# Will this change to a Trainium2 kernel pass its check?

The kernel runs 3 model parts in a row (vitl, musicgen, llama1b) on the 8 cores of one Trainium2 chip. It is written with Tile and Bass and kept as a source tree under src/, which a build step joins into one file. The check builds it, runs it in the instruction-level simulator with the race detector on, and compares the outputs with a reference. The source before the change passes.

## The change

~~~diff
--- a/src/common/stream.py
+++ b/src/common/stream.py
@@ -5,6 +5,8 @@
 class Weight:
     def __init__(self, step):
         self.step, self.pieces = step, []
+    def piece(self, kt):
+        return self.pieces[kt // self.step]
     def at(self, kt):
         return self.pieces[kt // self.step][:, kt % self.step, :]
 class Stream:
--- /dev/null
+++ b/src/llama1b/combine.py
@@ -0,0 +1,16 @@
+from src.common.dims import ACT, ALU, KT
+from src.common.order import whole
+from src.common.vectors import vec
+from src.llama1b.config import L
+def run(k, tiles):
+    nc, (scaled, added) = k.nc, k.s_heads[2:]
+    weights = {name: k.stream.w[L + name] for name, _ in tiles}
+    pieces = {id(p): p for name, kt in tiles for p in (weights[name].piece(kt), weights[name].piece(KT + kt))}
+    done = {(scaled, len(tiles)): whole(k.cols[1]), (added, len(tiles)): whole(k.cols[1], *pieces.values())}
+    with k.tc.tile_critical(name="llama_combine", done=done):
+        for n, (name, kt) in enumerate(tiles):
+            first, second = weights[name].at(kt), weights[name].at(KT + kt)
+            nc.scalar.activation(second, second, ACT.Identity, scale=vec(k, L + "g_m", KT + kt)).then_inc(scaled, 1)
+            nc.vector.wait_ge(scaled, n + 1)
+            nc.vector.scalar_tensor_tensor(first, first, vec(k, L + "g_m", kt), second, ALU.mult, ALU.add).then_inc(added, 1)
+
--- a/src/llama1b/gate_up.py
+++ b/src/llama1b/gate_up.py
@@ -1,27 +1,23 @@
 from src.common import exchange, warm
 from src.common.dims import ACT, ALU, KT, P
 from src.common.order import whole
-from src.common.vectors import vec
 from src.llama1b.config import EPS, L, PAIRS, ROWS, SENDERS
 def run(k):
-    nc, w, (gain, square, total, mean, root, copied) = k.nc, k.stream.w, k.s_attend[:6]
-    mm, scaled, silu, hid = k.s_attend[6:]
-    gates, ups = w[L + "w_gate"], w[L + "w_up"]
+    nc, w, (square, total, mean, root, copied) = k.nc, k.stream.w, k.s_attend[:5]
+    mm, scaled, silu, hid = k.s_attend[5:9]
+    weights = w[L + "w_gate"], w[L + "w_up"]
     tokens = lambda kt: k.uAll[kt // 4][:, :SENDERS, kt % 4, :]
-    order = [kt for c in range(2) for half in range(2) for kt in range(KT * half + 4 * c, KT * half + 4 * c + 4)]
-    split = lambda a: a.rearrange("p (r t) -> p r t", r=SENDERS)
-    sums = k.banks.f(3)[:ROWS, :ROWS]
+    used = [p for x in weights for p in x.pieces[: KT // x.step]]
+    sums = k.banks.f(3)[:ROWS, 0:1]
     pair = lambda g: k.banks.f(4 + g % 2)[:, : 4 * ROWS].rearrange("p (i t) -> p i t", i=4)
-    done = {(gain, 2 * KT): whole(k.cols[1]), (square, 2): [], (total, 2): whole(k.usq, k.ones, k.ones32, k.diag), (mean, 2): whole(*k.banks.t[2:4]), (root, 2): whole(k.minus_half, k.ident)}
-    done |= {(copied, 4): whole(k.uT, *k.uAll), (mm, PAIRS): whole(k.ug, *gates.pieces, *ups.pieces) + warm.spun(k)}
-    done |= {(scaled, PAIRS): whole(k.rms, *k.banks.t[4:6]), (silu, PAIRS): [], (hid, PAIRS): whole(*k.gu, k.silu)}
-    for g in range(PAIRS):
-        done[(hid, g + 1)] = whole(k.hid[g]) + done.get((hid, g + 1), [])
+    done = {(square, 2): [], (total, 2): whole(k.usq, k.ones, k.ones32, k.diag), (mean, 2): whole(*k.banks.t[2:4]), (root, 2): whole(k.minus_half, k.ident)}
+    done |= {(copied, 4): whole(k.uT, *k.uAll), (mm, PAIRS): whole(*used) + warm.spun(k)}
+    done |= {(scaled, PAIRS): whole(k.rms, *k.banks.t[4:6]), (silu, PAIRS): []} | {(hid, g + 1): whole(k.hid[g]) for g in range(PAIRS)}
+    done[(hid, PAIRS)] += whole(*k.gu, k.silu)
     with k.tc.tile_critical(name="llama_gate_up", done=done):
         for c in range(2):
-            nc.scalar.activation(k.usq[:, 4 * c : 4 * c + 4, :].rearrange("p k (r t) -> p r k t", r=SENDERS), k.uAll[c][:, :SENDERS, :, :], ACT.Square).then_inc(square, 1)
-            for kt in order[8 * c : 8 * c + 8]:
-                nc.vector.tensor_scalar(split(k.ug[:, kt, :]), tokens(kt % KT), vec(k, L + "g_m", kt), None, ALU.mult).then_inc(gain, 1)
+            out = k.usq[:, 4 * c : 4 * c + 4, :].rearrange("p k (r t) -> p r k t", r=SENDERS)
+            nc.scalar.activation(out, k.uAll[c][:, :SENDERS, :, :], ACT.Square).then_inc(square, 1)
         for i in range(4):
             out = k.uT[:, 4 * i : 4 * i + 4, :].rearrange("p k (r t) -> p r k t", r=SENDERS)
             nc.scalar.copy(out, k.uAll[i % 2][:, :SENDERS, :, :]).then_inc(copied, 1)
@@ -31,23 +27,21 @@
                 nc.tensor.wait_ge(scaled, g - 1)
             for i in range(4):
                 m = 2 * g + i % 2
-                for n, kt in enumerate(order):
-                    if g == i == 0:
-                        nc.tensor.wait_ge(gain, n + 1)
-                    one = nc.tensor.matmul(pair(g)[:, i, :], (gates, ups)[i // 2].at(kt)[:, m * P : (m + 1) * P], k.ug[:, kt, :], start=n == 0, stop=n == 2 * KT - 1)
-                    if g == i == n == 0:
+                for kt in range(KT):
+                    one = nc.tensor.matmul(pair(g)[:, i, :], weights[i // 2].at(kt)[:, m * P : (m + 1) * P], tokens(kt), start=kt == 0, stop=kt == KT - 1)
+                    if g == i == kt == 0:
                         one.then_inc(k.go, 1)
-                if g == 0 and i == 0:
+                if g == 0 and i == 1:
                     nc.tensor.wait_ge(square, 2)
                     for kt in range(KT):
-                        s = nc.tensor.matmul(sums[:, 0:1], k.usq[:, kt, :], k.ones[:, 0:1], start=kt == 0, stop=kt == KT - 1)
+                        s = nc.tensor.matmul(sums, k.usq[:, kt, :], k.ones[:, 0:1], start=kt == 0, stop=kt == KT - 1)
                     s.then_inc(total, 1)
-                if g == 1 and i == 0:
+                if g == 1 and i == 1:
                     nc.tensor.wait_ge(root, 2)
                     nc.tensor.matmul(k.banks.f(2)[:, :ROWS], k.ones32[:ROWS, :], k.diag[:], start=True, stop=True).then_inc(total, 1)
             one.then_inc(mm, 1)
         nc.vector.wait_ge(total, 1)
-        nc.vector.tensor_scalar(k.rms[:ROWS, 0:1], sums[:, 0:1], 1.0 / (P * KT), EPS, ALU.mult, ALU.add).then_inc(mean, 1)
+        nc.vector.tensor_scalar(k.rms[:ROWS, 0:1], sums, 1.0 / (P * KT), EPS, ALU.mult, ALU.add).then_inc(mean, 1)
         nc.gpsimd.wait_ge(mean, 1)
         nc.gpsimd.tensor_tensor(k.rms[:ROWS, 1:2], k.rms[:ROWS, 0:1], k.minus_half[:ROWS, :1], ALU.pow).then_inc(root, 1)
         nc.vector.wait_ge(root, 1)
--- a/src/llama1b/plan.py
+++ b/src/llama1b/plan.py
@@ -5,7 +5,6 @@
     k.uOwn = [ar.place(f"uOwn{c}", [P, KT // 2, MINE]) for c in range(2)]
     at = ar.mid
     k.uAll = [ar.place(f"uAll{c}", [P, 8, KT // 2, MINE], offset=at + 1536 * c) for c in range(2)]
-    k.ug = ar.place("ug", [P, 2 * KT, ROWS], offset=at + 3072)
     k.rms = ar.place("rms", [P, ROWS], F32, offset=at + 6144)
     k.usq = ar.place("usq", [P, KT, ROWS], offset=at + 6528)
     k.uSlice = ar.place("uSlice", [P, 2, ROWS], offset=at + 8064)
--- a/src/schedule.py
+++ b/src/schedule.py
@@ -1,7 +1,7 @@
 from src import weights
 from src.common import consts, heads, mlp, outproj, rownorm, rows_out, selfattn, vectors
 from src.common.stream import Stream
-from src.llama1b import down, gate_up
+from src.llama1b import combine, down, gate_up
 from src.llama1b import plan as llama_plan
 from src.llama1b import rows as llama_rows
 from src.musicgen import blocks as musicgen
@@ -67,7 +67,10 @@
     k.stream.load(weights.MUSICGEN_FEED_FORWARD, (k.go, 7))
     cross.attend(k)
     musicgen.cross_output(k)
+    tiles = [(name, kt) for name in ("w_gate", "w_up") for kt in range(8)]
+    combine.run(k, tiles[:11])
     musicgen.feed_forward(k)
+    combine.run(k, tiles[11:])
     k.stream.load(weights.LLAMA_ROWS, (k.go, 8))
     k.stream.load(weights.LLAMA_GATE_UP, (k.go, 9))
 def llama_layer(k):
~~~

## Review

The diff adds Weight.piece in src/common/stream.py and src/llama1b/combine.py, which multiplies weight tiles in place. From the first hunk: how does src/common/stream.py place and load the pieces that the new code overwrites?

~~~text
$ cat -n src/common/stream.py | sed -n '1,60p'
1	from src.common.arena import RING
2	from src.common.dims import P
3	from src.common.order import whole
4	SLOTS = 8
5	class Weight:
6	    def __init__(self, step):
7	        self.step, self.pieces = step, []
8	    def at(self, kt):
9	        return self.pieces[kt // self.step][:, kt % self.step, :]
10	class Stream:
11	    def __init__(self, k):
12	        self.k, self.at, self.n, self.w = k, 0, 0, {}
13	        self.sem = k.sems("stream", " ".join(f"s{i}" for i in range(SLOTS)))
14	    def load(self, plan, hold=None):
15	        nc, done, count = self.k.nc, {}, [0] * SLOTS
16	        with self.k.tc.tile_critical(name="stream", done=done):
17	            if hold is not None:
18	                nc.sync.wait_ge(*hold)
19	            for name, pieces, *some in plan:
20	                src = self.k.ins[name]
21	                kts, cols = src.shape[0] // P, src.shape[1]
22	                view = src.rearrange("(a p) c -> p a c", p=P)
23	                step = kts // pieces
24	                w = self.w.setdefault(name, Weight(step))
25	                for i in range(*some or (0, pieces)):
26	                    size = step * cols * 2
27	                    if self.at + size > RING:
28	                        self.at = 0
29	                    t = self.k.arena.place(f"{name}_{i}", [P, step, cols], offset=self.k.arena.ring + self.at)
30	                    self.at += size
31	                    s = self.n % SLOTS
32	                    if count[s]:
33	                        nc.sync.wait_ge(self.sem[s], 16 * count[s])
34	                    nc.sync.dma_start(out=t[:], in_=view[:, i * step : (i + 1) * step, :]).then_inc(self.sem[s], 16)
35	                    count[s] += 1
36	                    done[(self.sem[s], 16 * count[s])] = whole(t)
37	                    self.n += 1
38	                    w.pieces.append(t)
~~~

Stream.load places each piece in a ring at arena.ring plus self.at (lines 27-30), and a plan entry may load a range of pieces only (lines 19, 25). From the schedule hunk: in which order do the loads, the k.go holds, cross_output and feed_forward stand around the two new combine.run sites?

~~~text
$ cat -n src/schedule.py | sed -n '1,80p'
1	from src import weights
2	from src.common import consts, heads, mlp, outproj, rownorm, rows_out, selfattn, vectors
3	from src.common.stream import Stream
4	from src.llama1b import down, gate_up
5	from src.llama1b import plan as llama_plan
6	from src.llama1b import rows as llama_rows
7	from src.musicgen import blocks as musicgen
8	from src.musicgen import cross
9	from src.musicgen import plan as musicgen_plan
10	from src.musicgen import source
11	from src.vitl import blocks as vitl
12	from src.vitl import finish, inputs, norm_in
13	from src.vitl import plan as vitl_plan
14	def place(k):
15	    k.col, k.cols, k.vec_rows = {}, [], {}
16	    vitl_plan.place(k)
17	    rownorm.place(k)
18	    heads.place(k)
19	    selfattn.place(k)
20	    outproj.place(k)
21	    mlp.place(k)
22	    finish.place(k)
23	    musicgen_plan.place(k)
24	    llama_plan.place(k)
25	    rows_out.place(k)
26	    k.stream = Stream(k)
27	    k.go, k.s_pool = k.sems("stream", "go pool")
28	def run(k):
29	    place(k)
30	    with k.tc.manual_schedule():
31	        start(k)
32	        vitl_layer(k)
33	        musicgen_layer(k)
34	        llama_layer(k)
35	def start(k):
36	    load = k.stream.load
37	    inputs.positions(k)
38	    load(weights.FIRST)
39	    vectors.load(k, vectors.FIRST, k.nc.scalar, k.stream.sem[7])
40	    consts.build(k)
41	    load(weights.START)
42	    vectors.load(k, vectors.REST, k.nc.gpsimd, k.s_pool)
43	    inputs.run(k)
44	    load(weights.VITL_OUT, (k.go, 2))
45	    load(weights.VITL_FEED_FORWARD, (k.go, 3))
46	    load(weights.VITL_FINISH, (k.go, 4))
47	    norm_in.run(k)
48	    vectors.turn(k, vectors.FIRST, 0)
49	    norm_in.gains(k)
50	def vitl_layer(k):
51	    vitl.attention(k)
52	    vectors.turn(k, vectors.REST, 4)
53	    vitl.output(k)
54	    source.run(k)
55	    vitl.feed_forward(k)
56	    with vitl.opened_h(k) as cc:
57	        finish.run(k)
58	        vitl.gather_h(k, cc)
59	    rows_out.keep(k)
60	    k.stream.load(weights.MUSICGEN_HEADS, (k.go, 5))
61	def musicgen_layer(k):
62	    musicgen.attention(k)
63	    k.stream.load(weights.MUSICGEN_OUT, (k.go, 6))
64	    rows_out.store(k, 0)
65	    musicgen.output(k)
66	    cross.queries(k)
67	    k.stream.load(weights.MUSICGEN_FEED_FORWARD, (k.go, 7))
68	    cross.attend(k)
69	    musicgen.cross_output(k)
70	    musicgen.feed_forward(k)
71	    k.stream.load(weights.LLAMA_ROWS, (k.go, 8))
72	    k.stream.load(weights.LLAMA_GATE_UP, (k.go, 9))
73	def llama_layer(k):
74	    with llama_rows.opened(k) as cc:
75	        llama_rows.run(k)
76	        llama_rows.send(k, cc)
77	    rows_out.keep(k)
78	    rows_out.send(k, 1)
79	    rows_out.store(k, 1)
80	    with gate_up.opened(k) as cc:
~~~

Stream.load (src/common/stream.py lines 14-38) takes plans whose entries name pieces and optionally a range; the schedule hunk names weights.LLAMA_GATE_UP. Where in src/ are the plans that hold w_gate and w_up, with how many pieces and which ranges?

~~~text
$ grep -rnE 'w_gate|w_up|LLAMA_|MUSICGEN_|RING\b' src
src/main.py:7:    for name in ("vitl_w_q", "vitl_w_k", "vitl_w_v", "vitl_w_up", "musicgen_w_q", "musicgen_w_k", "musicgen_w_v", "musicgen_w_ck", "musicgen_w_cv",
src/main.py:8:                 "musicgen_w_up", "llama1b_w_gate", "llama1b_w_up", "llama1b_w_down"):
src/schedule.py:60:    k.stream.load(weights.MUSICGEN_HEADS, (k.go, 5))
src/schedule.py:63:    k.stream.load(weights.MUSICGEN_OUT, (k.go, 6))
src/schedule.py:67:    k.stream.load(weights.MUSICGEN_FEED_FORWARD, (k.go, 7))
src/schedule.py:71:    k.stream.load(weights.LLAMA_ROWS, (k.go, 8))
src/schedule.py:72:    k.stream.load(weights.LLAMA_GATE_UP, (k.go, 9))
src/common/arena.py:2:BIG, MID, WIDE, RING = 12544, 9984, 8192, 132 * 1024
src/common/arena.py:11:        self.at = self.ring + RING
src/common/stream.py:1:from src.common.arena import RING
src/common/stream.py:27:                    if self.at + size > RING:
src/common/mlp.py:21:    w_up, w_down = k.stream.w[layer + "w_up"], k.stream.w[layer + "w_down"]
src/common/mlp.py:22:    done = {(up, HT): whole(*w_up.pieces, *reads) + warm.spun(k), (hid, HT): whole(*banks.t[0:4]), (down, KT): whole(*w_down.pieces, k.hidT), (clear, PIECES): whole(*k.parts)}
src/common/mlp.py:33:            mm = nc.tensor.matmul(low[m], w_up.at(kt)[:, m * P : (m + 1) * P], rhs(kt), start=kt == 0, stop=kt == KT - 1)
src/weights.py:4:HEADS, OUT, FEED_FORWARD = (("w_q", 1), ("w_k", 1), ("w_v", 1)), ("w_o", 4), (("w_up", 2), ("w_down", 2))
src/weights.py:12:MUSICGEN_HEADS = named(MUSICGEN, ("w_co", 4, 2, 4), *FEED_FORWARD) + named(LLAMA, ("w_gate", 8, 0, 1))
src/weights.py:13:MUSICGEN_OUT = named(LLAMA, ("w_gate", 8, 1, 8), ("w_up", 8))
src/weights.py:14:MUSICGEN_FEED_FORWARD = named(LLAMA, ("w_down", 8, 0, 4))
src/weights.py:15:LLAMA_ROWS = named(LLAMA, ("w_down", 8, 4, 6))
src/weights.py:16:LLAMA_GATE_UP = named(LLAMA, ("w_down", 8, 6, 8))
src/llama1b/gate_up.py:9:    gates, ups = w[L + "w_gate"], w[L + "w_up"]
~~~

The plans stand in src/weights.py lines 4-16, and schedule.py lines 44-46 and 60-72 hold the loads on k.go. Open hazards: ring bytes shared by w_gate, w_up and later pieces; ordering of combine's in-place writes with the DMA and matmul; reuse of s_heads counts. From the plan grep: what are all the plan entries in ring order?

~~~text
$ cat -n src/weights.py | sed -n '1,20p'
1	from src.llama1b.config import L as LLAMA
2	from src.musicgen.config import L as MUSICGEN
3	from src.vitl.config import L as VITL
4	HEADS, OUT, FEED_FORWARD = (("w_q", 1), ("w_k", 1), ("w_v", 1)), ("w_o", 4), (("w_up", 2), ("w_down", 2))
5	def named(layer, *entries):
6	    return tuple((layer + name, *rest) for name, *rest in entries)
7	FIRST = named(VITL, *HEADS)
8	START = named(VITL, OUT) + named(MUSICGEN, ("w_ck", 1), ("w_cv", 1)) + named(VITL, *FEED_FORWARD)
9	VITL_OUT = named(MUSICGEN, *HEADS, (*OUT, 0, 1))
10	VITL_FEED_FORWARD = named(MUSICGEN, (*OUT, 1, 4), ("w_cq", 4, 0, 2))
11	VITL_FINISH = named(MUSICGEN, ("w_cq", 4, 2, 4), ("w_co", 4, 0, 2))
12	MUSICGEN_HEADS = named(MUSICGEN, ("w_co", 4, 2, 4), *FEED_FORWARD) + named(LLAMA, ("w_gate", 8, 0, 1))
13	MUSICGEN_OUT = named(LLAMA, ("w_gate", 8, 1, 8), ("w_up", 8))
14	MUSICGEN_FEED_FORWARD = named(LLAMA, ("w_down", 8, 0, 4))
15	LLAMA_ROWS = named(LLAMA, ("w_down", 8, 4, 6))
16	LLAMA_GATE_UP = named(LLAMA, ("w_down", 8, 6, 8))
~~~

The grep gave src/weights.py lines 4 and 12-16 as the plans and src/common/arena.py line 2 as RING. The diff takes k.s_heads[2:], k.s_attend[:5] and k.s_attend[5:9], k.cols[1], and drops k.ug. Where in src/ are these, k.go, and w_down made and used?

~~~text
$ grep -rnE 's_heads|s_attend|k\.go\b|cols\[|cols\b.*append|w_down|k\.ug\b|def whole|def sems|def vec\b|uAll|^(KT|P|HT|WIDTH|MINE|ROWS|SENDERS|PAIRS)|g_m' src
src/main.py:8:                 "musicgen_w_up", "llama1b_w_gate", "llama1b_w_up", "llama1b_w_down"):
src/main.py:10:    for name in ("vitl_w_down", "musicgen_w_down"):
src/vitl/norm_in.py:33:                        mm.then_inc(k.go, 1)
src/vitl/norm_in.py:39:    done[(even, 4)] += whole(k.cols[0])
src/vitl/norm_in.py:40:    done[(odd, 4)] += whole(k.cols[0])
src/vitl/finish.py:8:    done |= rownorm.norm_done(k, k.cols[1]) | rownorm.pair_done(k, False)
src/vitl/blocks.py:24:    with k.tc.tile_critical(name="vitl_bias", done={(scaled, 1): whole(k.b_q8, k.cols[0])}):
src/vitl/blocks.py:28:        heads.project(k, L, lambda kt: k.hT[kt][:], lhs, [*k.hT, k.b_q8, k.cols[0]], (k.b_q8[:], vec(k, L + "b_k")))
src/vitl/blocks.py:29:        selfattn.attend(k, L, False, vec(k, L + "b_v"), k.cols[:1])
src/vitl/blocks.py:34:        outproj.run(k, L + "out", w, lhs, [k.mixR, k.own, k.bias_rows], [k.own], k.bias_rows[0:1, :], L + "g_m", L + "b_m", (5, 14), True, ACT.Sigmoid)
src/musicgen/cross.py:29:    nc, (score, low, exp, total, norm, turn, even, odd, mixed, out) = k.nc, k.s_attend
src/musicgen/blocks.py:28:        outproj.run(k, L + "cross_out", w, lhs, [k.cmix], [k.hi, k.lo], None, L + "g_m", L + "b_m", (0, 14), False, ACT.Gelu_apprx_tanh)
src/schedule.py:27:    k.go, k.s_pool = k.sems("stream", "go pool")
src/schedule.py:44:    load(weights.VITL_OUT, (k.go, 2))
src/schedule.py:45:    load(weights.VITL_FEED_FORWARD, (k.go, 3))
src/schedule.py:46:    load(weights.VITL_FINISH, (k.go, 4))
src/schedule.py:60:    k.stream.load(weights.MUSICGEN_HEADS, (k.go, 5))
src/schedule.py:63:    k.stream.load(weights.MUSICGEN_OUT, (k.go, 6))
src/schedule.py:67:    k.stream.load(weights.MUSICGEN_FEED_FORWARD, (k.go, 7))
src/schedule.py:71:    k.stream.load(weights.LLAMA_ROWS, (k.go, 8))
src/schedule.py:72:    k.stream.load(weights.LLAMA_GATE_UP, (k.go, 9))
src/common/selfattn.py:12:    k.s_attend = k.sems("attend", "score low exp total norm turn even odd mix out")
src/common/selfattn.py:15:    score, low, exp, total, norm, turn, even, odd, mixed, out = k.s_attend
src/common/dims.py:8:P = 128
src/common/dims.py:12:KT = D // P
src/common/dims.py:14:PAD = 64
src/common/mlp.py:5:HT = 4
src/common/mlp.py:6:PIECES = 2
src/common/mlp.py:21:    w_up, w_down = k.stream.w[layer + "w_up"], k.stream.w[layer + "w_down"]
src/common/mlp.py:22:    done = {(up, HT): whole(*w_up.pieces, *reads) + warm.spun(k), (hid, HT): whole(*banks.t[0:4]), (down, KT): whole(*w_down.pieces, k.hidT), (clear, PIECES): whole(*k.parts)}
src/common/mlp.py:28:        done[(hid, HT)] += whole(*k.sig, k.cols[1])
src/common/mlp.py:35:                mm.then_inc(k.go, 1)
src/common/mlp.py:52:            mm = nc.tensor.matmul(high[n], w_down.at(m)[:, i * P : (i + 1) * P], k.hidT[:, m, :], start=m == 0, stop=m == HT - 1)
src/common/order.py:1:def whole(*tensors):
src/common/vectors.py:5:    ("vitl_g_m", 8), ("vitl_b_m", 8), ("vitl_b_up", 4), ("musicgen_g_a", 8), ("musicgen_b_a", 8), ("musicgen_g_c", 8), ("musicgen_b_c", 8),
src/common/vectors.py:6:    ("musicgen_g_m", 8), ("musicgen_b_m", 8), ("llama1b_g_m", 16),
src/common/vectors.py:13:    k.cols.append(cols)
src/common/vectors.py:27:        nc.vector.tensor_copy(cols[:, :total], k.banks.h(bank)[:, :total]).then_inc(copied, 1)
src/common/vectors.py:31:            nc.vector.tensor_scalar(cols[:, total : total + 4], vec(k, "vitl_b_up", 0, 4), 1.702, None, ALU.mult).then_inc(copied, 1)
src/common/vectors.py:32:def vec(k, name, i=0, n=1):
(72 lines in all)
~~~

weights.py lines 12-16 give the llama order: w_gate, w_up, then w_down in ranges 0-4, 4-6, 6-8 after go 7, 8, 9; s_attend names ten semaphores (selfattn.py line 12), so the slices fit. The list was cut before llama1b. From the w_down lines: what does down.py wait for and read?

~~~text
$ cat -n src/llama1b/down.py | sed -n '1,60p'
1	from concourse import bass
2	from src.common import exchange, rank0
3	from src.common.dims import P
4	from src.common.order import whole
5	from src.llama1b.config import L, OUT, PAIRS, ROWS
6	def run(k):
7	    nc, w, (sliced, mm, out) = k.nc, k.stream.w[L + "w_down"], k.s_heads[:3]
8	    ps = k.banks.f(6)[:ROWS, :OUT]
9	    pid = nc.sync.partition_id()
10	    done = {(sliced, 16): whole(k.uT, k.uSlice), (mm, 1): whole(*k.hidAll, *w.pieces, k.ident), (out, 1): whole(k.lown, k.banks.t[6])}
11	    with k.tc.tile_critical(name="llama_down", done=done):
12	        nc.sync.dma_start(out=k.uSlice[:], in_=k.uT[:, bass.ds(pid * 2, 2), :]).then_inc(sliced, 16)
13	        nc.tensor.wait_ge(sliced, 16)
14	        for b in range(2):
15	            nc.tensor.matmul(ps[:, b * P : (b + 1) * P], k.uSlice[:, b, :], k.ident[:], start=b == 0, stop=False, skip_group_check=True)
16	        for g in range(PAIRS):
17	            for r in range(8):
18	                for i in range(2):
19	                    last = (g, r, i) == (PAIRS - 1, 7, 1)
20	                    one = nc.tensor.matmul(ps, k.hidAll[g][:, r, i * ROWS : (i + 1) * ROWS], w.at(8 * r + 2 * g + i), start=False, stop=last, skip_group_check=True)
21	        one.then_inc(mm, 1)
22	        nc.vector.wait_ge(mm, 1)
23	        nc.vector.tensor_copy(k.lown[:], ps).then_inc(out, 1)
24	def store(k):
25	    with exchange.opened(k, [k.lall[:]]) as cc:
26	        rank0.send(k, cc, [[k.lall[:, r, :]] for r in range(8)], [k.lown[:]])
27	    k.nc.sync.dma_start(out=k.outs[2].rearrange("p (r f) -> p r f", r=8), in_=k.lall[:])
~~~

The earlier grep put the MLP's use of w_up and w_down at src/common/mlp.py lines 21-52, with a k.go increment on line 35. The diff puts combine.run on either side of musicgen.feed_forward: what does this MLP read, write and signal there?

~~~text
$ cat -n src/common/mlp.py | sed -n '1,70p'
1	from src.common.dims import ACT, ALU, F32, KT, OWN, P, PAD, TOK
2	from src.common import warm
3	from src.common.order import whole
4	from src.common.vectors import vec
5	HT = 4
6	PIECES = 2
7	ORDER = (0, 1, 4, 5, 2, 3, 6, 7)
8	def place(k):
9	    ar = k.arena
10	    k.sig = [ar.place(f"sig{i}", [P, TOK], F32, offset=ar.mid + 1536 * i) for i in range(2)]
11	    k.hidT = ar.place("hidT", [P, HT, TOK], offset=ar.mid + 3072)
12	    k.part = [ar.place(f"part{g}", [P, 8, 4 * OWN], offset=ar.big + 3072 * g) for g in range(PIECES)]
13	    k.parts = [ar.place(f"parts{g}", [P, 8 * 4 * OWN + PAD - OWN], offset=ar.big + 6144 + 3136 * g) for g in range(PIECES)]
14	    k.s_mlp = k.sems("mlp", "up sig hid down even odd clear")
15	def tile(i):
16	    return i % 4 // 2, i // 4 * 2 + i % 2
17	def messages(k, g):
18	    return k.parts[g][:, : 8 * 4 * OWN].rearrange("p (r f) -> p r f", r=8)
19	def run(k, layer, rhs, reads, quick, spins):
20	    nc, banks, (up, sig, hid, down, even, odd, clear) = k.nc, k.banks, k.s_mlp
21	    w_up, w_down = k.stream.w[layer + "w_up"], k.stream.w[layer + "w_down"]
22	    done = {(up, HT): whole(*w_up.pieces, *reads) + warm.spun(k), (hid, HT): whole(*banks.t[0:4]), (down, KT): whole(*w_down.pieces, k.hidT), (clear, PIECES): whole(*k.parts)}
23	    for g in range(PIECES):
24	        done[(even, 2 * g + 2)] = whole(k.part[g], *(banks.t[4:7] if g == PIECES - 1 else []))
25	        done[(odd, 2 * g + 2)] = whole(k.part[g], *(banks.t[0:7] if g == PIECES - 1 else []))
26	    if quick:
27	        done[(sig, HT)] = []
28	        done[(hid, HT)] += whole(*k.sig, k.cols[1])
29	    low = [banks.f(m)[:, :TOK] for m in range(HT)]
30	    high = [banks.f(b)[:, :TOK] for b in (4, 5, 6, 0, 1, 2, 3, 4)]
31	    def upward(m, half):
32	        for kt in range(4 * half, 4 * half + 4):
33	            mm = nc.tensor.matmul(low[m], w_up.at(kt)[:, m * P : (m + 1) * P], rhs(kt), start=kt == 0, stop=kt == KT - 1)
34	            if m == kt == 0:
35	                mm.then_inc(k.go, 1)
36	        if half:
37	            mm.then_inc(up, 1)
38	    def hidden(m):
39	        nc.scalar.wait_ge(up, m + 1)
40	        if quick:
41	            if m >= 2:
42	                nc.scalar.wait_ge(hid, m - 1)
43	            nc.scalar.activation(k.sig[m % 2][:], low[m], ACT.Sigmoid, bias=vec(k, "quick", m), scale=1.702).then_inc(sig, 1)
44	            nc.vector.wait_ge(sig, m + 1)
45	            nc.vector.scalar_tensor_tensor(k.hidT[:, m, :], low[m], vec(k, layer + "b_up", m), k.sig[m % 2][:], ALU.add, ALU.mult).then_inc(hid, 1)
46	        else:
47	            nc.scalar.activation(k.hidT[:, m, :], low[m], ACT.Gelu_apprx_tanh).then_inc(hid, 1)
48	    def downward(n, first, last):
49	        i = ORDER[n]
50	        for m in range(first, last):
51	            nc.tensor.wait_ge(hid, m + 1)
52	            mm = nc.tensor.matmul(high[n], w_down.at(m)[:, i * P : (i + 1) * P], k.hidT[:, m, :], start=m == 0, stop=m == HT - 1)
53	        if last == HT:
54	            mm.then_inc(down, 1)
55	    with k.tc.tile_critical(name=layer + "mlp", done=done):
56	        for g in range(PIECES):
57	            nc.gpsimd.memset(k.parts[g][:, 8 * 4 * OWN :], 0.0).then_inc(clear, 1)
58	        warm.spin(k, spins)
59	        for half in range(2):
60	            for m in range(HT):
61	                upward(m, half)
62	        for m in range(HT):
63	            hidden(m)
64	        for n in range(3):
65	            downward(n, 0, HT - 1)
66	        for n in range(KT):
67	            if n == KT - 1:
68	                nc.tensor.wait_ge(even, 1)
69	            downward(n, HT - 1 if n < 3 else 0, HT)
70	            g, at = tile(ORDER[n])
~~~

The diff also deletes ug and keeps uAll in src/llama1b/plan.py. In src/llama1b/plan.py, where are uAll, uT and usq placed?

~~~text
$ grep -rnE . src/llama1b/plan.py
1:from src.common.dims import F32, KT, P
2:from src.llama1b.config import MINE, OUT, PAIRS, ROWS
3:def place(k):
4:    ar = k.arena
5:    k.uOwn = [ar.place(f"uOwn{c}", [P, KT // 2, MINE]) for c in range(2)]
6:    at = ar.mid
7:    k.uAll = [ar.place(f"uAll{c}", [P, 8, KT // 2, MINE], offset=at + 1536 * c) for c in range(2)]
8:    k.ug = ar.place("ug", [P, 2 * KT, ROWS], offset=at + 3072)
9:    k.rms = ar.place("rms", [P, ROWS], F32, offset=at + 6144)
10:    k.usq = ar.place("usq", [P, KT, ROWS], offset=at + 6528)
11:    k.uSlice = ar.place("uSlice", [P, 2, ROWS], offset=at + 8064)
12:    k.hid = [ar.place(f"hid{g}", [P, 2 * ROWS], offset=at + 8448 + 384 * g) for g in range(PAIRS)]
13:    at = ar.wide
14:    k.uT = ar.place("uT", [P, 2 * KT, ROWS], offset=at)
15:    k.gu = [ar.place(f"gu{i}", [P, 4, ROWS], F32, offset=at + 3072 + 1536 * i) for i in range(2)]
16:    k.silu = ar.place("silu", [P, 2, ROWS], F32, offset=at + 6144)
17:    k.diag = ar.place("diag", [ROWS, ROWS], F32, offset=at + 7424)
18:    k.lown = ar.place("lown", [ROWS, OUT], offset=at + 6912)
19:    at = ar.big
20:    k.hidAll = [ar.place(f"hidAll{g}", [P, 8, 2 * ROWS], offset=at + 3072 * g) for g in range(PAIRS)]
21:    k.lall = ar.place("lall", [ROWS, 8, OUT])
~~~

combine and gate_up each hand a done list to Tile. schedule.py line 30 uses manual_schedule. Where in lib/concourse are tile_critical, manual_schedule and the done argument defined?

~~~text
$ grep -rnE 'def (tile_critical|manual_schedule|release|_critical\w*)|done\b.*(dict|None|:)|manual_schedule' lib/concourse
(library or docs, not printed)
~~~

down.py lines 7-23 take s_heads[:3] and read uT; mlp.py lines 22-35 show its done lists and one k.go increment; plan.py places uAll at mid. The last grep pointed to tile_rust.pyi line 849 for tile_critical. Open: does entry make each engine wait for the tiles that combine and the new matmuls touch, and are counts cleared?

~~~text
$ cat -n lib/concourse/tile_rust.pyi | sed -n '849,928p'
(library or docs, not printed)
~~~

The stub at tile_rust.pyi lines 849-855 gives only the type of done, so entry waits and clears stay open. Like Stream.load (stream.py line 15), combine counts from the section's entry on reused semaphores. From tile_critical's done argument: what do the docs say on the counts of reused semaphores?

~~~text
$ grep -rnE '`done`|done=|tile_critical|critical section' docs
(library or docs, not printed)
~~~

In 02-tile.md, line 147 says that the values in done count from the section's start, so several sections may use one semaphore: reuse of s_heads and later s_attend closes. From the diff's k.s_heads[2:], k.ug and uAll: how many semaphores does s_heads hold, who still names ug, who writes uAll, and what lies at ar.mid?

~~~text
$ grep -rnE 's_heads|k\.ug\b|uAll\b|ar\.mid|lambda kt|gate_up\.|down\.(run|store)|combine' src
src/vitl/blocks.py:7:    return lambda kt: k.hAll[kt // 4][:, :, kt % 4, :]
src/vitl/blocks.py:11:    return lambda kt: k.mixR[:, kt * OWN : kt * OWN + PAD]
src/vitl/blocks.py:26:    lhs = lambda kt, t: k.hT[kt][:, t * P : (t + 1) * P]
src/vitl/blocks.py:28:        heads.project(k, L, lambda kt: k.hT[kt][:], lhs, [*k.hT, k.b_q8, k.cols[0]], (k.b_q8[:], vec(k, L + "b_k")))
src/musicgen/plan.py:9:    at = ar.mid
src/musicgen/blocks.py:15:    lhs = lambda kt, t: k.hT[kt][:, t * P : (t + 1) * P]
src/musicgen/blocks.py:26:    w, lhs = k.stream.w[L + "w_co"], lambda kt: k.cmix[:, kt, :]
src/schedule.py:80:    with gate_up.opened(k) as cc:
src/schedule.py:81:        gate_up.run(k)
src/schedule.py:82:        gate_up.send(k, cc)
src/schedule.py:83:    down.run(k)
src/schedule.py:84:    down.store(k)
src/common/mlp.py:10:    k.sig = [ar.place(f"sig{i}", [P, TOK], F32, offset=ar.mid + 1536 * i) for i in range(2)]
src/common/mlp.py:11:    k.hidT = ar.place("hidT", [P, HT, TOK], offset=ar.mid + 3072)
src/common/heads.py:9:    k.s_heads = k.sems("heads", "mm q k v")
src/common/heads.py:11:    nc, w, (mm, q, kk, v) = k.nc, k.stream.w, k.s_heads
src/llama1b/down.py:7:    nc, w, (sliced, mm, out) = k.nc, k.stream.w[L + "w_down"], k.s_heads[:3]
src/llama1b/rows.py:5:    nc, ready, hi, (turn, out, _, _) = k.nc, k.s_fold, k.s_pair[0], k.s_heads
src/llama1b/rows.py:22:    return exchange.opened(k, [t[:] for t in k.uAll])
src/llama1b/rows.py:25:        exchange.gather(cc, c, exchange.flat(k.uAll[c]), exchange.flat(k.uOwn[c]))
src/llama1b/plan.py:6:    at = ar.mid
src/llama1b/plan.py:7:    k.uAll = [ar.place(f"uAll{c}", [P, 8, KT // 2, MINE], offset=at + 1536 * c) for c in range(2)]
src/llama1b/plan.py:8:    k.ug = ar.place("ug", [P, 2 * KT, ROWS], offset=at + 3072)
src/llama1b/gate_up.py:10:    tokens = lambda kt: k.uAll[kt // 4][:, :SENDERS, kt % 4, :]
src/llama1b/gate_up.py:16:    done |= {(copied, 4): whole(k.uT, *k.uAll), (mm, PAIRS): whole(k.ug, *gates.pieces, *ups.pieces) + warm.spun(k)}
src/llama1b/gate_up.py:22:            nc.scalar.activation(k.usq[:, 4 * c : 4 * c + 4, :].rearrange("p k (r t) -> p r k t", r=SENDERS), k.uAll[c][:, :SENDERS, :, :], ACT.Square).then_inc(square, 1)
src/llama1b/gate_up.py:24:                nc.vector.tensor_scalar(split(k.ug[:, kt, :]), tokens(kt % KT), vec(k, L + "g_m", kt), None, ALU.mult).then_inc(gain, 1)
src/llama1b/gate_up.py:27:            nc.scalar.copy(out, k.uAll[i % 2][:, :SENDERS, :, :]).then_inc(copied, 1)
src/llama1b/gate_up.py:37:                    one = nc.tensor.matmul(pair(g)[:, i, :], (gates, ups)[i // 2].at(kt)[:, m * P : (m + 1) * P], k.ug[:, kt, :], start=n == 0, stop=n == 2 * KT - 1)
~~~

The grep shows four names in s_heads (heads.py line 9), ug named in plan.py and gate_up.py, which the diff rewrites, and uAll written by the gather of rows.py line 25. The printed lines list no writer of uAll after gate_up. Still open: the place of go 7 and the rounding. Does the changed kernel pass?

## Verdict

1. The change folds the two halves of w_gate and w_up, with their gains, in place before gate_up, so its matmuls read uAll directly over KT tiles.
2. Order: formerly gain guarded ug. Now (added, len(tiles)) finishes the pieces after their last DVE write, and gate_up lists the first halves under mm. w_up's piece for kt 2 and 3 spans both combine sections and is listed in both.
3. Inside combine, scaled orders Activation before DVE; each kt touches its own columns.
4. Semaphores: s_heads holds four (heads.py line 9). rows.py and down.py reuse them, but values count from section entry (02-tile.md line 147).
5. Ring: stream.py lines 27-30 and weights.py lines 12-16 put w_down after w_gate and w_up. The sizes were not all read, so a wrap onto them is likely absent, not proved.
6. Deadlock: schedule.py line 67 holds w_down for go 7 before combine. The go increments read (mlp.py line 35, gate_up) are on the tensor engine, outside combine. Where go 7 comes was not read; a cycle is unlikely.
7. uAll is listed under copied, not mm; no printed line overwrites it afterwards. Its strided operand resembles hAll in vitl/blocks.py line 7.
8. The weightiest risk is the place of go 7 in step 6, left open, with bfloat16 rounding likely within tolerance. The likely outcome is a pass.

Forecast: passes.

## The check

~~~text
tile_stack_vitl_musicgen_llama1b.py: 37 modules, 1164 lines
Relative error of output 0 in the simulator: 3.893e-03
Relative error of output 1 in the simulator: 6.061e-03
Relative error of output 2 in the simulator: 7.058e-03
1 passed
~~~

## What the pass rests on

The check passed with relative errors up to 7.058e-03, so the rounding that was open came out within tolerance. In src/llama1b/combine.py, Activation writes second in place and Vector reads it as in1; 02-tile.md line 118 says that Tile puts no wait of its own between two instructions of one section body. Does nc.vector.wait_ge(scaled, n + 1) alone order the two accesses?

In src/llama1b/combine.py, nc.vector.wait_ge(scaled, n + 1) makes the vector engine read the scaled second half of a weight only after the activation that scales it in place has finished. Both instructions stand in one tile_critical section, and Tile puts no wait of its own between them. Without that line the vector engine can read second while the scalar engine still writes it, so the race detector should report a data race on a second-half piece of llama1b w_gate in the first combine section. The done keys still hold every increment of both semaphores, so the build should not refuse the kernel.

~~~diff
--- a/src/llama1b/combine.py
+++ b/src/llama1b/combine.py
@@ -11,6 +11,5 @@
         for n, (name, kt) in enumerate(tiles):
             first, second = weights[name].at(kt), weights[name].at(KT + kt)
             nc.scalar.activation(second, second, ACT.Identity, scale=vec(k, L + "g_m", KT + kt)).then_inc(scaled, 1)
-            nc.vector.wait_ge(scaled, n + 1)
             nc.vector.scalar_tensor_tensor(first, first, vec(k, L + "g_m", kt), second, ALU.mult, ALU.add).then_inc(added, 1)
 
~~~

The build should succeed and the simulator should stop with a RaceCondition between the activation's write and the vector engine's read of a second-half piece of llama1b_w_gate, likely llama1b_w_gate_4, in llama_combine.

~~~text
tile_stack_vitl_musicgen_llama1b.py: 37 modules, 1163 lines
E   concourse.bass_interp.WorkerRaceCondition: Worker process crashed during simulation: 1 (exit code 1), 2 (exit code 1), 3 (exit code 1), 4 (exit code 1), 5 (exit code 1), 6 (exit code 1), 7 (exit code 1), 8 (exit code 1)
E   Worker 1 raised bass_rust.RaceCondition: Single-core race (core 0)
E   READ(timed_kernel/llama1b_w_gate_4_1647) without proper synchronization with prior op WRITE(timed_kernel/llama1b_w_gate_4_1647) which is Activation instruction #70, but this READ is only synchronized with Activation instructions through #69.
E   Prior Instruction I-2106 : ACT Activation wait:S[stream_s4]>=96 out=[dt.bfloat16@timed_kernel/llama1b_w_gate_4_1647_set:[[2048, 128], [1, 1024]]] in=[dt.bfloat16@timed_kernel/llama1b_w_gate_4_1647_set:[[2048, 128], [1, 1024]], 0, dt.float32@timed_kernel/cols_vitl_g_m_271_set+76:[[88, 128], [1, 1]], 0] func=ActivationFunctionType.Identity  update:S[heads_k]++1 layer=timed_kernel
E   Current Instruction I-2107 : DVE TensorScalarPtr wait:S[stream_s0]>=80 out=[dt.bfloat16@timed_kernel/llama1b_w_gate_0_1125_set:[[2048, 128], [1, 1024]]] in=[dt.bfloat16@timed_kernel/llama1b_w_gate_0_1125_set:[[2048, 128], [1, 1024]], dt.float32@timed_kernel/cols_vitl_g_m_271_set+68:[[88, 128], [1, 1]], dt.bfloat16@timed_kernel/llama1b_w_gate_4_1647_set:[[2048, 128], [1, 1024]]] op0=AluOpType.mult reverse0=False op1=AluOpType.add reverse1=False apply_transpose=False is_tensor_scalar_addr=False is_scalar_tensor_tensor=True is_tensor_tensor_scan=False negate_second_output=False  update:S[heads_v]++1 layer=timed_kernel
E   Prior WRITE AP: PhysicalAccessPattern(ap=[[2048, 128], [1, 1024]], offset=0, dtype=dt.bfloat16, dynamic_ap_info=None, memref='timed_kernel/llama1b_w_gate_4_1647', memsetref='timed_kernel/llama1b_w_gate_4_1647_set', shape_register=None, bass_ap=None)
E   Current READ AP: PhysicalAccessPattern(ap=[[2048, 128], [1, 1024]], offset=0, dtype=dt.bfloat16, dynamic_ap_info=None, memref='timed_kernel/llama1b_w_gate_4_1647', memsetref='timed_kernel/llama1b_w_gate_4_1647_set', shape_register=None, bass_ap=None)
E   Shadow view of prior WRITE:1013
E   Shadow view of current READ:1013
E   Prior Instruction Traceback:
E     File "test_sim_stack_vitl_musicgen_llama1b.py", line 1161, in test_tile_stack_vitl_musicgen_llama1b
E       _rtest()
E     File "test_sim_stack_vitl_musicgen_llama1b.py", line 867, in test_tile_stack_vitl_musicgen_llama1b
E       _ret = tile_stack_vitl_musicgen_llama1b_kernel(tc, ins, outs)
E     File "src/main.py:16, in tile_stack_vitl_musicgen_llama1b_kernel
E       schedule__run(common_context__Kernel(tc, ins, outs))
E     File "src/schedule.py:33, in schedule__run
E       schedule__musicgen_layer(k)
E     File "src/schedule.py:71, in schedule__musicgen_layer
E       llama1b_combine__run(k, tiles[:11])
E     File "src/llama1b/combine.py:13, in llama1b_combine__run
E       nc.scalar.activation(second, second, common_dims__ACT.Identity, scale=common_vectors__vec(k, llama1b_config__L + "g_m", common_dims__KT + kt)).then_inc(scaled, 1)
E   Current Instruction Traceback:
E     File "test_sim_stack_vitl_musicgen_llama1b.py", line 1161, in test_tile_stack_vitl_musicgen_llama1b
E       _rtest()
E     File "test_sim_stack_vitl_musicgen_llama1b.py", line 867, in test_tile_stack_vitl_musicgen_llama1b
E       _ret = tile_stack_vitl_musicgen_llama1b_kernel(tc, ins, outs)
E     File "src/main.py:16, in tile_stack_vitl_musicgen_llama1b_kernel
E       schedule__run(common_context__Kernel(tc, ins, outs))
E     File "src/schedule.py:33, in schedule__run
E       schedule__musicgen_layer(k)
E     File "src/schedule.py:71, in schedule__musicgen_layer
E       llama1b_combine__run(k, tiles[:11])
E     File "src/llama1b/combine.py:14, in llama1b_combine__run
E       nc.vector.scalar_tensor_tensor(first, first, common_vectors__vec(k, llama1b_config__L + "g_m", kt), second, common_dims__ALU.mult, common_dims__ALU.add).then_inc(added, 1)
E   caused by RuntimeError: in instruction I-2107: OpDebugInfo(OpDebugInfoData { op_name: None, tensorizer_id: None, filename: Some("tile_stack_vitl_musicgen_llama1b.py"), lineno: Some(586), bass_funcname: Some("llama1b_combine__run"), kernel_name: Some("test_tile_stack_vitl_musicgen_llama1b:timed_kernel"), 
E   (The other workers' errors are in this exception's `raised`, and on stderr.)
1 failed
~~~

## Why

In src/llama1b/combine.py the scalar engine scales the second half of a weight in place and increments scaled. The vector engine waits for scaled to reach n + 1, then adds that half to the first times its gain. The changed kernel passed. With that wait removed, the run ended in a RaceCondition: the vector read of llama1b_w_gate_4 was not ordered after Activation instruction #70. The runs do not isolate the hand-over of the folded pieces to gate_up through added, nor the ring placement or the hold on k.go.

Where one engine wrote data that another read in the same section, ug in the old gate_up and the second half in combine, the versions that passed had the reader wait on a count that the writer increments; combine without that wait failed.

Read before the verdict: src/common/stream.py:1-60, src/schedule.py:1-80, src/weights.py:1-20, src/llama1b/down.py:1-60, src/common/mlp.py:1-70, lib/concourse/tile_rust.pyi:849-928.
